# Will this change to a Trainium2 kernel pass its check?

The kernel runs 3 model parts in a row (bertl, mixerl, mpt1b) on the 8 cores of one Trainium2 chip. It is written with Tile and Bass and kept as a source tree under src/, which a build step joins into one file. The check builds it, runs it in the instruction-level simulator with the race detector on, and compares the outputs with a reference. The source before the change passes.

## The change

~~~diff
--- a/src/bertl/attention.py
+++ b/src/bertl/attention.py
@@ -62,6 +62,7 @@
         late = chain(*(inproj.project(k, w, 1, c0, 320, dve=(0, 1), bank=bank) for w, c0, bank in (("wk", 0, 7), ("wk", 320, 6), ("wq", 0, 7))))
         for i in probs.pipeline(k, (0, 1), late):
             scores.rows(k, bank=6) if i == 1 else None
+        residual.add(k, "xoA", "xoA", "r_bo")
         probs.divide(k, 0, 1)
         s.makes(k.mixed, a["mixA"])
         p = [f"p{i}" for i in range(4)]
--- a/src/bertl/residual.py
+++ b/src/bertl/residual.py
@@ -11,11 +11,10 @@
     rows, (_, _, _, pair) = GROUPS["A"][1], ROWS["A"]
     with Section(k, "start_a") as s:
         for n in range(2):
-            for i, x in enumerate(("xoA", "r_bo")):
-                mm = nc.tensor.matmul(a.pairs[pair][:rows, n, :], lhsT=a["ident"][:rows, :rows], rhs=a[x][:rows, n * 512 : (n + 1) * 512], start=i == 0, stop=False)
+            mm = nc.tensor.matmul(a.pairs[pair][:rows, n, :], lhsT=a["ident"][:rows, :rows], rhs=a["xoA"][:, n * 512 : (n + 1) * 512], start=True, stop=False)
         m = s.pe.mark(mm)
         nc.tensor.keepalive_nop([nc.tensor.lower_ap(a["wo"][:])])
-        s.ends(m, a["xoA"], a["r_bo"], a["ident"], a.pairs[pair], a["wo"])
+        s.ends(m, a["xoA"], a["ident"], a.pairs[pair], a["wo"])
 def biases(k):
     with Section(k, "biases"):
         add(k, "r_bab", "r_ba", "r_bd")
--- a/src/mixerl/channelnorm.py
+++ b/src/mixerl/channelnorm.py
@@ -37,10 +37,9 @@
         s.ends(s.pe.last(), a["n1"], a["ident"])
 def keep(k):
     a, v = k.a, k.nc.vector
-    x, (high, low) = a["x1m"], (a["kept"][:, i] for i in range(2))
+    x = a["x1m"]
     with Section(k, "keep_m") as s:
         s.dve.wait(s.dve.mark(v.tensor_tensor(out=x[:], in0=x[:], in1=a["r_bcd"][:], op=ALU.add)))
-        s.dve.wait(s.dve.mark(v.tensor_copy(out=high, in_=x[:64])))
-        m = s.dve.mark(v.tensor_tensor(out=low, in0=x[:64], in1=high, op=ALU.subtract))
+        m = s.dve.mark(v.tensor_copy(out=a["kept"][:], in_=x[:64]))
         s.ends(m, x, a["r_bcd"], a["kept"])
 
--- a/src/mixerl/finish.py
+++ b/src/mixerl/finish.py
@@ -18,8 +18,7 @@
     nc, a = k.nc, k.a
     with Section(k, "add_kept_m") as s:
         for n in range(2):
-            for i in range(2):
-                mm = nc.tensor.matmul(a.pairs[PARTS[0][2]][:64, n, :], lhsT=a["ident"][:64, :64], rhs=a["kept"][:, i, COLS[n]], start=i == 0, stop=False)
+            mm = nc.tensor.matmul(a.pairs[PARTS[0][2]][:64, n, :], lhsT=a["ident"][:64, :64], rhs=a["kept"][:, COLS[n]], start=True, stop=False)
         s.ends(s.pe.mark(mm), a["ident"], a["kept"], a.pairs[PARTS[0][2]])
 def add_first(k):
     with Section(k, "add_first_m") as s:
--- a/src/mixerl/plan.py
+++ b/src/mixerl/plan.py
@@ -17,7 +17,7 @@
     "o2": (190976, (128, 6, 128), BF, 3, 3),
     "n1": (196096, (96, 1024), BF, 3, 3),
     "y1": (196096, (96, 1024), BF, 4, 5),
-    "kept": (34816, (64, 2, 1024), BF, 4, 4),
+    "kept": (34816, (64, 1024), BF, 4, 4),
 }
 for _i, (_a, _b) in enumerate(CHUNKS):
     PLAN[f"n1T{_i}"] = (206848 + 256 * _a, (128, 8, 16 * (_b - _a)), BF, 3, 4)
--- a/src/schedule.py
+++ b/src/schedule.py
@@ -90,11 +90,12 @@
             send_part(k, link, f"rp{j}", f"part{j}", early if j < 4 else None)
         for c in range(2):
             mlp.ups(k, a["wu"], a[f"allxA{c}"], a[f"hidA{c}"], a["cols0"], bertl.COL["b_up"], c)
+            k.stream.drip(1)
         part(0, 1)
         outproj.project_b(k)
-        k.stream.drip(3)
-        part(1, 2)
-        units(2, (0, 1), 1)
+        k.stream.drip(1)
+        part(1)
+        units(2, (0, 1))
         outproj.flip_b(k)
         for name in ("A3", "B0", "B1"):
             link.gather(a["allx" + name][:], a["x1T" + name][:], "R p k t -> S p R k t")
@@ -132,7 +133,7 @@
         behind = link.group(4)
         down(k, "wd", "hidB0", 1, "part7")
         channelnorm.norm(k)
-        k.stream.drip(2)
+        k.stream.drip(3)
         down(k, "wd", "hidB1", 0, "part8")
         channelnorm.flip(k)
         for c in range(4):
@@ -158,7 +159,7 @@
         unit(0, 1)
         stores = {(1, 1): 0, (1, 3): 2, (2, 1): 4}
         for name in (*((1, m) for m in range(1, 4)), *((2, m) for m in range(4))):
-            unit(name, 1)
+            unit(name, 1, 2 * (name[0] == 2 and name[1] > 1))
             if name in stores:
                 k.stream.turn()
                 store_tiles(k, 0, stores[name], stores[name] + 2)
@@ -181,7 +182,7 @@
         for j in (4, 5):
             unit(j, 0)
             send_part(k, link, f"mrp{j}", f"mpart{j}", last)
-        k.stream.drip(7)
+        k.stream.drip(6)
         mpt1b_finish.odd_rows(k)
         secondnorm.add_up(k, "B", [6, 7, 8, 9])
         secondnorm.second_norm(k, "B")
@@ -198,7 +199,7 @@
             mlp.up(k, a.pieces(f"pwu{m // 4}0", 4), halves, a["phid"], m, None, 0, wm=m % 4, begun=started[m] if m < 2 else None, q=mpt1b.Q)
             store_tiles(k, *next(copies))
         for i, (g, n, c0, _) in enumerate(mpt1b.PIECES):
-            if i == 2:
+            if i == 0:
                 finish.finish_last(k)
                 rows_out(k, link, 1, 4, 6, a["y1"][64:96])
             if i in (3, 4):
~~~

## Review

The change touches residual.add, the kept tile, drips in schedule.py and the place of finish_last. This look opens src/schedule.py from its start: in what order do the first stream drips and sends stand before the change?

~~~text
$ cat -n src/schedule.py | sed -n '1,75p'
1	from concourse.mybir import EngineType
2	from src.bertl import config as bertl
3	from src.bertl import loads as bertl_loads
4	from src.bertl import outproj, residual, secondnorm
5	from src.bertl import plan as bertl_plan
6	from src.bertl.attention import group_a, group_b
7	from src.common import consts, gain, layout, mlp, plan, rows, stream
8	from src.common.arena import Arena, plan_of
9	from src.common.ctx import Ctx
10	from src.common.exchange import Link
11	from src.common import output
12	from src.common.section import Sems
13	from src.common.warm import warm
14	from src.mixerl import channelnorm, finish, tokenmix, tokennorm
15	from src.mixerl import config as mixerl
16	from src.mixerl import loads as mixerl_loads
17	from src.mixerl import plan as mixerl_plan
18	from src.mpt1b import config as mpt1b
19	from src.mpt1b import finish as mpt1b_finish
20	from src.mpt1b import fold, norm
21	from src.mpt1b import loads as mpt1b_loads
22	from src.mpt1b import plan as mpt1b_plan
23	def run(tc, ins, outs):
24	    k = Ctx(tc, ins, outs)
25	    k.a = Arena(tc.nc, plan_of([plan.PLAN, bertl_plan.PLAN, mixerl_plan.PLAN, mpt1b_plan.PLAN]))
26	    k.sems, k.stream = Sems(tc), stream.Stream(k)
27	    k.every = output.buffers(k)
28	    with tc.manual_schedule():
29	        tc.nc.scalar.preload_act_table_set("natural_log_exp_and_others")
30	        bertl_loads.head(k)
31	        rows.table(k, 4)
32	        consts.matrices(k)
33	        bertl_loads.value_bias(k)
34	        consts.other_heads(k)
35	        mixerl_loads.rows(k)
36	        bertl_loads.rest(k)
37	        bertl_loads.vectors(k, "vecs1", mixerl.VECS)
38	        mixerl_loads.weights(k)
39	        rows.broadcast(k, *("r_" + n for n, _ in (*bertl_loads.ROWS, *mixerl_loads.ROWS)))
40	        bertl_loads.own_rows(k)
41	        mixerl_loads.later(k)
42	        for part in ((0, 1), (0, 0), (1, 0), (1, 1)):
43	            mpt1b_loads.up(k, *part)
44	        mpt1b_loads.down(k)
45	        first_link(k)
46	        second_link(k)
47	        third_link(k)
48	        fourth_link(k)
49	def up(k, w, x, hid, m, layer, drips=0):
50	    cols, col = ("cols0", bertl.COL["b_up"]) if layer == "bertl" else ("cols1", mixerl.COL["b_c0up"])
51	    mlp.up(k, k.a[w], k.a[x], k.a[hid], m, k.a[cols], col)
52	    k.stream.drip(drips)
53	def down(k, w, hid, j, part, drips=0):
54	    mlp.down(k, k.a[w], k.a[hid], j, k.a[part])
55	    k.stream.drip(drips)
56	def send_part(k, link, dst, src, group=None):
57	    link.scatter(k.a[dst][:], k.a[src][:], "R (S q) n -> S (R q) n", group=group, S=8)
58	def rows_out(k, link, i, first, last, src):
59	    output.gather_rows(link, k.every[i][128 * first : 128 * last, :], src)
60	def store_tiles(k, i, first, last):
61	    out, src = (t[128 * first : 128 * last, :].rearrange("(a e) c -> e a c", e=16) for t in (k.outs[i], k.every[i]))
62	    output.store(k, out, src)
63	def first_link(k):
64	    a = k.a
65	    with Link(k, "attention", 5, [a[n][:] for n in ("recvA", "recvB", *(f"allxA{c}" for c in range(3)))]) as link:
66	        group_a(k)
67	        k.pid = k.nc.sync.partition_id()
68	        k.pid_both = k.nc.partition_id([EngineType.SP, EngineType.Activation])
69	        link.scatter(a["recvA"][:], a["mixA"][:], "R p S t -> S p R t")
70	        residual.start_a(k)
71	        k.stream.drip(10)
72	        group_b(k)
73	        for c in range(3):
74	            link.gather(a[f"allxA{c}"][:], a[f"x1TA{c}"][:], "R p k t -> S p R k t")
75	        link.scatter(a["recvB"][:], a["mixB"][:], "R p S t -> S p R t")
~~~

Lines 63-75 show start_a after the recvA scatter, then 10 drips, then group_b; the lines after that are not yet known. This look reads them: what do part and units do at the edited places?

~~~text
$ cat -n src/schedule.py | sed -n '76,150p'
76	        k.nc.scalar.preload_act_table_set("gelu_apprx_tanh_and_others")
77	        residual.biases(k)
78	        residual.keep(k, "A")
79	def second_link(k):
80	    a = k.a
81	    outs = [a[n][:] for n in ("allxA3", "allxB0", "allxB1", *(f"rp{j}" for j in range(6)), "ht", "ot")]
82	    with Link(k, "tokens", 10, [*outs, k.every[0][0:768, :]]) as link:
83	        def units(c, ms, drips=0):
84	            for m in ms:
85	                up(k, "wu", f"allxA{c}", f"hidA{c}", m, "bertl", drips)
86	        early = link.group(4)
87	        def part(j, drips=0):
88	            c, at = layout.chunk(j, bertl.CHUNKS)
89	            down(k, "wd", f"hidA{c}", at, f"part{j}", drips)
90	            send_part(k, link, f"rp{j}", f"part{j}", early if j < 4 else None)
91	        for c in range(2):
92	            mlp.ups(k, a["wu"], a[f"allxA{c}"], a[f"hidA{c}"], a["cols0"], bertl.COL["b_up"], c)
93	        part(0, 1)
94	        outproj.project_b(k)
95	        k.stream.drip(3)
96	        part(1, 2)
97	        units(2, (0, 1), 1)
98	        outproj.flip_b(k)
99	        for name in ("A3", "B0", "B1"):
100	            link.gather(a["allx" + name][:], a["x1T" + name][:], "R p k t -> S p R k t")
101	        consts.columns(k, "vecs1", "cols1", 6)
102	        consts.selectors(k)
103	        residual.keep(k, "B")
104	        units(2, (2, 3))
105	        for j in range(2, 5):
106	            part(j)
107	        units(3, range(4))
108	        secondnorm.add_kept(k)
109	        part(5)
110	        secondnorm.add_up(k, "A", [0, 1, 2, 3])
111	        secondnorm.add_up(k, "A", [4])
112	        gain.start_fold(k, "cwu", "cols1", mixerl.COL["b_c0"], mixerl.COL["b_c0up"], 0)
113	        secondnorm.add_up(k, "A", [5])
114	        k.stream.drip(6)
115	        secondnorm.second_norm(k, "A")
116	        tokennorm.norm(k)
117	        link.scatter(a["ht"][:], a["h"][:], "R (j q) (S c) -> S (R q) j c", hold=True, S=8, q=16)
118	        gain.finish_fold(k, "cwu", "cols1", mixerl.COL["g_c0"])
119	        for j in (0, 3):
120	            rows_out(k, link, 0, j, j + 3, a["y0A"][16 * j : 16 * j + 48])
121	        for i in range(2):
122	            for m in range(4):
123	                up(k, "wu", f"allxB{i}", f"hidB{i}", m, "bertl")
124	        down(k, "wd", "hidB0", 0, "part6")
125	        tokenmix.sums(k)
126	        tokenmix.mix(k)
127	        link.scatter(a["ot"][:], a["o2"][:], "R (S q) j c -> S (j q) (R c)", hold=True, S=8, q=16)
128	def third_link(k):
129	    a = k.a
130	    outs = (*(f"alln{c}" for c in range(4)), *(f"mrp{j}" for j in range(6)), *(f"rp{j}" for j in range(6, 10)), "palln0", "palln1")
131	    with Link(k, "channels", 11, [*(a[n][:] for n in outs), k.every[1][0:512, :]]) as link:
132	        behind = link.group(4)
133	        down(k, "wd", "hidB0", 1, "part7")
134	        channelnorm.norm(k)
135	        k.stream.drip(2)
136	        down(k, "wd", "hidB1", 0, "part8")
137	        channelnorm.flip(k)
138	        for c in range(4):
139	            link.gather(a[f"alln{c}"][:], a[f"n1T{c}"][:], "R p k t -> S p R k t")
140	        channelnorm.keep(k)
141	        down(k, "wd", "hidB1", 1, "part9")
142	        warm(k, 6, 0)
143	        early = link.group(3)
144	        folds = iter(range(16))
145	        def unit(name, n_folds, drips=0):
146	            if isinstance(name, tuple):
147	                up(k, "cwu", f"alln{name[0]}", f"mhid{name[0]}", name[1], "mixerl", drips)
148	            else:
149	                c, at = layout.chunk(name)
150	                down(k, "cwd", f"mhid{c}", at, f"mpart{name}", drips)
~~~

This look reads the rest of the file: where does finish_last stand against the PIECES loop, and where are the other drips?

~~~text
$ cat -n src/schedule.py | sed -n '151,230p'
151	                if name < 4:
152	                    send_part(k, link, f"mrp{name}", f"mpart{name}", early if name < 3 else None)
153	            for _ in range(n_folds):
154	                fold.fold(k, next(folds))
155	        for m in range(4):
156	            unit((0, m), 1)
157	        unit((1, 0), 1)
158	        unit(0, 1)
159	        stores = {(1, 1): 0, (1, 3): 2, (2, 1): 4}
160	        for name in (*((1, m) for m in range(1, 4)), *((2, m) for m in range(4))):
161	            unit(name, 1)
162	            if name in stores:
163	                k.stream.turn()
164	                store_tiles(k, 0, stores[name], stores[name] + 2)
165	        for j in range(1, 4):
166	            unit(j, 1)
167	        for j in range(6, 10):
168	            send_part(k, link, f"rp{j}", f"part{j}", behind)
169	        finish.add_kept(k)
170	        unit((3, 0), 0)
171	        finish.add_first(k)
172	        finish.finish_first(k, lambda *sums: norm.norm(k, *sums))
173	        k.stream.drip(3)
174	        for m in range(1, 4):
175	            unit((3, m), 0)
176	        norm.flip(k)
177	        for h in range(2):
178	            link.gather(a[f"palln{h}"][:], a[f"pnT{h}"][:], "R p k t -> S p R k t")
179	        rows_out(k, link, 1, 0, 4, a["y1"][0:64])
180	        last = link.group(2)
181	        for j in (4, 5):
182	            unit(j, 0)
183	            send_part(k, link, f"mrp{j}", f"mpart{j}", last)
184	        k.stream.drip(7)
185	        mpt1b_finish.odd_rows(k)
186	        secondnorm.add_up(k, "B", [6, 7, 8, 9])
187	        secondnorm.second_norm(k, "B")
188	def fourth_link(k):
189	    a = k.a
190	    assert not k.stream.waiting
191	    copies = ((i, j, j + 1) for i, j in (*((1, j) for j in range(4)), *((0, j) for j in range(6, 10)), (1, 4), (1, 5)))
192	    outs = [f"prp{i}" for i in range(len(mpt1b.PIECES))] + ["all_y2" + name for name, _, _ in mpt1b.PARTS]
193	    with Link(k, "mpt", 16, [*(a[n][:] for n in outs), k.every[0][768:1280, :], k.every[1][512:768, :]]) as link:
194	        rows_out(k, link, 0, 6, 10, a["y0B"][:])
195	        halves = [a[f"palln{h}"] for h in range(2)]
196	        started = [mlp.begin(k, a.pieces("pwu00", 4), halves, m) for m in range(2)]
197	        for m in range(8):
198	            mlp.up(k, a.pieces(f"pwu{m // 4}0", 4), halves, a["phid"], m, None, 0, wm=m % 4, begun=started[m] if m < 2 else None, q=mpt1b.Q)
199	            store_tiles(k, *next(copies))
200	        for i, (g, n, c0, _) in enumerate(mpt1b.PIECES):
201	            if i == 2:
202	                finish.finish_last(k)
203	                rows_out(k, link, 1, 4, 6, a["y1"][64:96])
204	            if i in (3, 4):
205	                store_tiles(k, *next(copies))
206	            mlp.down(k, a.pieces(f"pwd{n}", 4), a["phid"], g, a[f"ppart{i}"], c0)
207	            group = link.group(1 + (n == 0)) if n != 1 else group
208	            link.scatter(a[f"prp{i}"][:], a[f"ppart{i}"][:], "R (S x) n -> S (R x) n", group=group, S=8)
209	            for j in mpt1b.SUMS.get(i, ()):
210	                finish_piece(k, link, j)
211	def finish_piece(k, link, i):
212	    g, n, c0, w = mpt1b.PIECES[i]
213	    name, pieces, first = mpt1b.part(i)
214	    mpt1b_finish.finish(k, name, pieces, first)
215	    w, c0 = w * len(pieces), 512 * (n - len(pieces) + 1) + c0
216	    gathered = k.a["all_y2" + name][:]
217	    link.gather(gathered, k.a["y2" + name][16 * first : 16 * first + w // 8], "R (b x) c -> S (R x) (b c)", x=16)
218	    if i == len(mpt1b.PIECES) - 1:
219	        parts = [name for name, _, _ in mpt1b.PARTS]
220	        output.settle(k, [f"ppart{j}" for j in range(3, 9)] + [f"prp{j}" for j in range(9)] + ["y2" + p for p in parts[-3:]] + ["all_y2" + p for p in parts[:-1]] + [f"pwd{j}.{m}" for j in (0, 2, 3) for m in range(4)], ["sel", "power"])
221	    output.store(k, k.outs[2][128 * g : 128 * g + 128, c0 : c0 + w], gathered, act=i in (5, 7))
~~~

Net drips of the diff on these lines: the second link goes from 1+3+2+2=8 to 2+1+1=4, the third gains 1 at line 135, 4 at units (2, 2) and (2, 3), and loses 1 at line 184, so the total is kept. Hazards so far: late weight loads, lost waits, kept bytes, finish_last order. What does drip issue, and what does it wait on?

~~~text
$ cat -n src/common/stream.py | sed -n '1,70p'
1	RING = 8
2	class Stream:
3	    def __init__(self, k):
4	        self.k, self.n, self.waiting = k, 0, []
5	        self.ring, self.turn_of_ring = [k.tc.alloc_semaphore(f"load_{i}") for i in range(RING)], 0
6	        self.softs = 0
7	        self.gate_sem, self.gates = k.tc.alloc_semaphore("gate"), 0
8	    def _next(self, n=1):
9	        at = self.turn_of_ring
10	        self.turn_of_ring += n
11	        return [(at + i) % RING for i in range(n)]
12	    def _soft(self):
13	        self.softs += 1
14	        return self.k.tc.alloc_semaphore(f"load_soft{self.softs}")
15	    def _section(self, done):
16	        self.n += 1
17	        return self.k.tc.tile_critical(name=f"load{self.n}", done=done)
18	    def load(self, tensor, parts, queue=None):
19	        sem = self._soft() if queue is self.k.nc.gpsimd else self.ring[self._next()[0]]
20	        with self._section({(sem, 16 * len(parts)): [tensor[:]]}):
21	            for out, src in parts:
22	                (queue or self.k.nc.sync).dma_start(out=out, in_=src).then_inc(sem, 16)
23	    def indirect(self, tensors, start):
24	        sem = self._soft()
25	        with self._section({(sem, 16): [t[:] for t in tensors]}):
26	            start().then_inc(sem, 16)
27	    def rows(self, pairs):
28	        sem = self.ring[self._next()[0]]
29	        with self._section({(sem, 16 * len(pairs)): [t[:] for t, _ in pairs]}):
30	            for tensor, src in pairs:
31	                self.k.nc.sync.dma_start(out=tensor[0:1, :], in_=src[:].unsqueeze(0)).then_inc(sem, 16)
32	    def _pieces(self, tensor, src):
33	        kt, m = tensor.shape[1], tensor.shape[2]
34	        rows = src[:, :].rearrange("(k p) m -> p k m", p=128)
35	        step = max(1, 1024 // m)
36	        return [(tensor, tensor[:, i : i + step, :], rows[:, i : i + step, :]) for i in range(0, kt, step)]
37	    def _load(self, pieces, gate=False):
38	        k, sems, counts, done = self.k, self.ring, [0] * RING, {}
39	        with self._section(done):
40	            if gate:
41	                self._gate()
42	            for r, (tensor, out, src) in zip(self._next(len(pieces)), pieces):
43	                if counts[r]:
44	                    k.nc.sync.wait_ge(sems[r], counts[r])
45	                k.nc.sync.dma_start(out=out, in_=src).then_inc(sems[r], 16)
46	                counts[r] += 16
47	                done.setdefault((sems[r], counts[r]), []).append(tensor[:])
48	    def weight(self, tensor, src, when=None):
49	        (when or self.now)(self._pieces(tensor, src))
50	    def _gate(self):
51	        self.gates += 1
52	        self.k.nc.tensor.nop().then_inc(self.gate_sem, 1)
53	        self.k.nc.sync.wait_ge(self.gate_sem, self.gates)
54	    def turn(self):
55	        with self._section({}):
56	            self._gate()
57	    def now(self, pieces):
58	        self._load(list(pieces))
59	    def later(self, pieces):
60	        self.waiting += pieces
61	    def drip(self, n=1):
62	        if n and self.waiting:
63	            self._load(self.waiting[:n], True)
64	            del self.waiting[:n]
~~~

In src/common/stream.py lines 37-64 drip, through _load, opens a section with a gate: one tensor nop that the sync engine awaits, then n pieces. This look opens the edited residual file: what do add and start_a read and end before the change?

~~~text
$ cat -n src/bertl/residual.py | sed -n '1,50p'
1	from src.bertl.config import GROUPS, ROWS
2	from src.common import norms
3	from src.common.ctx import ALU, BF
4	from src.common.section import Section
5	def add(k, out, x, y):
6	    a, s = k.a, k.s
7	    m = s.dve.mark(k.nc.vector.tensor_tensor(out=a[out][:], in0=a[x][:], in1=a[y][: a[x].shape[0]], op=ALU.add))
8	    s.ends(m, a[out], a[x], a[y])
9	def start_a(k):
10	    nc, a = k.nc, k.a
11	    rows, (_, _, _, pair) = GROUPS["A"][1], ROWS["A"]
12	    with Section(k, "start_a") as s:
13	        for n in range(2):
14	            for i, x in enumerate(("xoA", "r_bo")):
15	                mm = nc.tensor.matmul(a.pairs[pair][:rows, n, :], lhsT=a["ident"][:rows, :rows], rhs=a[x][:rows, n * 512 : (n + 1) * 512], start=i == 0, stop=False)
16	        m = s.pe.mark(mm)
17	        nc.tensor.keepalive_nop([nc.tensor.lower_ap(a["wo"][:])])
18	        s.ends(m, a["xoA"], a["r_bo"], a["ident"], a.pairs[pair], a["wo"])
19	def biases(k):
20	    with Section(k, "biases"):
21	        add(k, "r_bab", "r_ba", "r_bd")
22	def kept(k, g):
23	    return k.a[ROWS[g][1]][: GROUPS[g][1]].bitcast(BF)[:, :1024]
24	def keep(k, g):
25	    a, v = k.a, k.nc.vector
26	    rows = GROUPS[g][1]
27	    sn, tn, i, _ = ROWS[g]
28	    mean, r = a[f"ln{i}"][:rows, 12:13], a[f"ln{i}"][:rows, 16:17]
29	    x, t = a[sn][:rows], a[tn][:rows]
30	    with Section(k, "keep" + g) as s:
31	        if g == "A":
32	            s.dve.wait(s.dve.mark(v.tensor_tensor(out=x, in0=a["nrmA"][:], in1=a["r_ga"][:rows], op=ALU.mult)))
33	            m = s.dve.mark(v.tensor_tensor(out=kept(k, g), in0=x, in1=a["r_bab"][:rows], op=ALU.add))
34	        else:
35	            s.dve.wait(norms.affine(k, s.dve, x, t, x, mean, r, a["r_ga"][:rows], a["r_bab"][:rows]))
36	            m = s.dve.mark(v.tensor_copy(out=kept(k, g), in_=x))
37	        s.ends(m, a[sn], a[tn], a["nrmA"] if g == "A" else a[f"ln{i}"], a["r_ga"], a["r_bab"])
~~~

This look opens the section and semaphore helpers: what do makes and ends of a Section order between tiles?

~~~text
$ cat -n src/common/section.py | sed -n '1,80p'
1	class Line:
2	    def __init__(self, section, eng, sem):
3	        self.section, self.eng, self.sem, self.n, self.seen = section, eng, sem, 0, {}
4	    def mark(self, inst):
5	        inst.then_inc(self.sem, 1)
6	        self.n += 1
7	        self.section.order.append((self.sem, self.n))
8	        return self, self.n
9	    def wait(self, *marks):
10	        for m in marks:
11	            if isinstance(m, list):
12	                self.wait(*m)
13	            elif m is not None and m[0].section is self.section and self.seen.get(m[0], 0) < m[1]:
14	                self.eng.wait_ge(m[0].sem, m[1])
15	                self.seen[m[0]] = m[1]
16	    def last(self):
17	        return (self, self.n) if self.n else None
18	class Sems:
19	    def __init__(self, tc):
20	        names = ("pe", "act", "dve", "pool")
21	        self.sets = [{n: tc.alloc_semaphore(f"{n}_{i}") for n in names} for i in range(3)]
22	        self.turn = 0
23	    def take(self):
24	        self.turn += 1
25	        return self.sets[self.turn % len(self.sets)]
26	class Section:
27	    def __init__(self, k, name):
28	        self.k, self.name = k, name
29	    def __enter__(self):
30	        nc, sems = self.k.nc, self.k.sems.take()
31	        self.pe = Line(self, nc.tensor, sems["pe"])
32	        self.act = Line(self, nc.scalar, sems["act"])
33	        self.dve = Line(self, nc.vector, sems["dve"])
34	        self.pool = Line(self, nc.gpsimd, sems["pool"])
35	        self.done, self.sole, self.rest, self.order = {}, set(), [], []
36	        self.k.s = self
37	        self.guard = self.k.tc.tile_critical(name=self.name, done=self.done)
38	        self.guard.__enter__()
39	        return self
40	    def ends(self, mark, *tensors):
41	        if mark[0].section is self:
42	            self.rest.append((mark, tensors))
43	    def makes(self, mark, *tensors):
44	        self.sole.add((mark[0], mark[1]))
45	        self._list(mark, tensors)
46	    def _list(self, mark, tensors):
47	        self.done.setdefault((mark[0].sem, mark[1]), []).extend(t[:] for t in tensors)
48	    def __exit__(self, *exc):
49	        if exc[0] is None:
50	            for (line, n), tensors in self.rest:
51	                if (line, n) in self.sole:
52	                    if (line, line.n) in self.sole:
53	                        line.wait(line.last())
54	                        line.mark(line.eng.nop())
55	                    n = next(i for i in range(n, line.n + 1) if (line, i) not in self.sole)
56	                self._list((line, n), tensors)
57	            for line in (self.pe, self.act, self.dve, self.pool):
58	                if line.n:
59	                    self.done.setdefault((line.sem, line.n), [])
60	            done = {key: self.done[key] for key in self.order if key in self.done}
61	            self.done.clear()
62	            self.done.update(done)
63	        return self.guard.__exit__(*exc)
~~~

The addition to xoA has ends with its own mark. Cumulative pieces are 24 old and 20 new after line 114. Which pieces are queued by later in mpt1b, in which order?

~~~text
$ cat -n src/mpt1b/loads.py | sed -n '1,50p'
1	def _block(k, name, src, row, col):
2	    for i, w in enumerate(k.a.pieces(name, 4)):
3	        r = row + 256 * i
4	        yield w, w[:], src[r : r + 256, col : col + 512].rearrange("(k p) m -> p k m", p=128)
5	def _up(k, h, i):
6	    return _block(k, f"pwu{h}{i}", k.ins["mpt1b_w_up"], 1024 * i, 512 * h)
7	def up(k, h, i):
8	    k.stream.later(_up(k, h, i))
9	def down(k):
10	    for i in (1, 2, 0, 3):
11	        k.stream.later(_block(k, f"pwd{i}", k.ins["mpt1b_w_down"], 0, 512 * i))
~~~

Queue order is cwd, pwu01, 00, 10, 11, pwd1, 2, 0, 3, since line 42 of src/schedule.py lists (0, 1) before (0, 0). This look opens the mixerl plan: which bytes does kept span from 34816?

~~~text
$ cat -n src/mixerl/plan.py | sed -n '1,70p'
1	from src.common.ctx import BF, F32
2	from src.common.layout import CHUNKS
3	PLAN = {
4	    "wtu": (6144, (128, 6, 512), BF, 0, 3),
5	    "wtd": (12288, (128, 4, 768), BF, 0, 3),
6	    "cwu": (18432, (128, 8, 512), BF, 0, 4),
7	    "cwd": (26624, (128, 4, 1024), BF, 0, 4),
8	    "r_gt": (79872, (128, 128), BF, 0, 4),
9	    "r_bt": (81920, (128, 128), BF, 0, 4),
10	    "wsum": (608, (128, 4), F32, 2, 3),
11	    "r_bcd": (83968, (96, 1024), BF, 0, 4),
12	    "ht": (4544, (128, 6, 128), BF, 1, 3),
13	    "ot": (194048, (96, 1024), BF, 1, 3),
14	    "x1m": (174592, (96, 1024), F32, 3, 4),
15	    "h": (187904, (96, 1024), BF, 3, 3),
16	    "h1": (189952, (128, 4, 128), BF, 3, 3),
17	    "o2": (190976, (128, 6, 128), BF, 3, 3),
18	    "n1": (196096, (96, 1024), BF, 3, 3),
19	    "y1": (196096, (96, 1024), BF, 4, 5),
20	    "kept": (34816, (64, 2, 1024), BF, 4, 4),
21	}
22	for _i, (_a, _b) in enumerate(CHUNKS):
23	    PLAN[f"n1T{_i}"] = (206848 + 256 * _a, (128, 8, 16 * (_b - _a)), BF, 3, 4)
24	    PLAN[f"alln{_i}"] = (88576 + 2048 * _a, (128, 8, 8, 16 * (_b - _a)), BF, 3, 4)
25	    PLAN[f"mhid{_i}"] = (109056 + 1024 * _a, (128, 4, _b - _a, 128), BF, 4, 4)
26	for _j, _at in enumerate((67584, 69632, 71680, 77824, 133632, 135680)):
27	    PLAN[f"mpart{_j}"] = (115200 + 2048 * _j, (128, 1024), BF, 4, 4)
28	    PLAN[f"mrp{_j}"] = (_at, (128, 1024), BF, 4, 4)
~~~

kept now spans [34816, 36864), inside its old bytes. This look opens the mpt1b plan: where do the dripped weights lie, and in which phases?

~~~text
$ cat -n src/mpt1b/plan.py | sed -n '1,70p'
1	from src.common.ctx import BF, F32
2	from src.mpt1b.config import PARTS, PIECES
3	PLAN = {
4	    "odd": (6144, (128, 2, 128), BF, 4, 5),
5	    "fold0": (137728, (128, 512), F32, 4, 4),
6	    "fold1": (139776, (128, 512), F32, 4, 4),
7	    "phid": (96768, (128, 8, 2, 128), BF, 5, 5),
8	    "pn": (117248, (96, 1024), BF, 5, 5),
9	}
10	for _n, _at, _first in (("00", 145920, 1), ("01", 179200, 1), ("10", 154112, 2), ("11", 162304, 2)):
11	    for _i in range(4):
12	        PLAN[f"pwu{_n}.{_i}"] = (_at + 2048 * _i, (128, 2, 512), BF, _first, 5)
13	for _i, (_at, _first) in enumerate(((187904, 4), (198144, 3), (51200, 4), (59392, 4))):
14	    for _j in range(4):
15	        PLAN[f"pwd{_i}.{_j}"] = (_at + 2048 * _j, (128, 2, 512), BF, _first, 5)
16	for _i in range(2):
17	    PLAN[f"palln{_i}"] = (127488 + 2048 * _i, (128, 8, 4, 32), BF, 4, 5)
18	    PLAN[f"pnT{_i}"] = (119296 + 256 * _i, (128, 4, 32), BF, 5, 5)
19	for _i, (_, _, _c0, _w) in enumerate(PIECES):
20	    _at = 1024 * (_i - (_c0 > 0)) + 2 * _c0
21	    PLAN[f"prp{_i}"] = (100864 + _at, (128, _w), BF, 5, 5)
22	    PLAN[f"ppart{_i}"] = (109056 + _at, (128, _w), BF, 5, 5)
23	_at = 10240
24	for _j, (_n, _pieces, _) in enumerate(PARTS):
25	    _w = sum(PIECES[_i][3] for _i in _pieces)
26	    PLAN["all_y2" + _n] = (_at, (128, _w), BF, 5, 5)
27	    PLAN["y2" + _n] = (67584 + 256 * _j, (128, 128), BF, 5, 5)
28	    _at += 2 * _w
~~~

The order is cwd 1-4, pwu01 5-8, pwu00 9-12, pwu10 13-16, pwu11 17-20, pwd1 21-24, pwd2 25-28, pwd0 29-32, pwd3 33-36. The new order holds pwd0.1 (piece 30, [189952, 192000)) at line 173. This look opens the bertl plan: where do xoA and r_bo lie, and what lies at the bytes of the dripped weights?

~~~text
$ cat -n src/bertl/plan.py | sed -n '1,80p'
1	from src.bertl.config import CHUNKS
2	from src.common.ctx import BF, F32
3	PLAN = {
4	    "part": (4384, (128, 10, 2, 2), F32, 0, 1),
5	    "bv": (4544, (128, 128), BF, 0, 0),
6	    "neg": (4800, (128, 10, 2), F32, 0, 0),
7	    "wo": (34816, (128, 8, 1024), BF, 0, 2),
8	    "wu": (51200, (128, 8, 512), BF, 0, 3),
9	    "wd": (59392, (128, 4, 1024), BF, 0, 3),
10	    "recvA": (86016, (128, 8, 80), BF, 0, 1),
11	    "recvB": (87296, (128, 8, 80), BF, 0, 2),
12	    "y0B": (86016, (64, 1024), BF, 4, 5),
13	    "xT0": (129536, (128, 8, 640), BF, 0, 0),
14	    "xT1": (139776, (128, 8, 640), BF, 0, 0),
15	    "s": (133632, (128, 1024), F32, 1, 3),
16	    "t": (137728, (128, 1024), F32, 1, 3),
17	    "s2": (141824, (128, 1024), F32, 1, 4),
18	    "t2": (170496, (128, 1024), F32, 2, 4),
19	    "wq": (150016, (128, 8, 128), BF, 0, 0),
20	    "wk": (152064, (128, 8, 128), BF, 0, 0),
21	    "wv": (154112, (128, 8, 128), BF, 0, 0),
22	    "q0": (156160, (128, 1280), BF, 0, 1),
23	    "q1": (158720, (128, 1280), BF, 0, 1),
24	    "k0": (161280, (128, 1280), BF, 0, 1),
25	    "k1": (163840, (128, 1280), BF, 0, 1),
26	    "v": (168960, (128, 10, 256), BF, 0, 1),
27	    "nm": (174080, (128, 10, 128), BF, 0, 1),
28	    "mixA": (176640, (128, 8, 80), BF, 0, 1),
29	    "mixB": (177920, (128, 8, 80), BF, 0, 1),
30	    "xbB": (187904, (80, 1024), F32, 0, 2),
31	    "xoA": (202240, (80, 1024), BF, 0, 1),
32	    "xoB": (204288, (80, 1024), BF, 0, 1),
33	    "nrmB": (192000, (80, 1024), BF, 1, 2),
34	    "nrmA": (196096, (80, 1024), BF, 1, 2),
35	    "r_bab": (198144, (96, 1024), F32, 0, 2),
36	    "y0A": (209408, (96, 1024), BF, 2, 4),
37	}
38	for _i, _n in enumerate(("bo", "ga", "ba", "gm", "bm", "bd")):
39	    PLAN["r_" + _n] = (67584 + 2048 * _i, (96, 1024), BF, 0, 4 if _n in ("gm", "bm") else 2)
40	for _i, (_a, _b) in enumerate(CHUNKS):
41	    PLAN[f"x1TA{_i}"] = (206336 + 256 * _a, (128, 8, 16 * (_b - _a)), BF, 1, 1) if _a < 5 else (178176, (128, 8, 16), BF, 2, 2)
42	    PLAN[f"allxA{_i}"] = (88576 + 2048 * _a, (128, 8, 8, 16 * (_b - _a)), BF, 0, 2)
43	    PLAN[f"hidA{_i}"] = (203264 + 1024 * _a, (128, 4, _b - _a, 128), BF, 2, 2)
44	for _i in range(2):
45	    PLAN[f"x1TB{_i}"] = (202240 + 512 * _i, (128, 8, 32), BF, 2, 2)
46	    PLAN[f"allxB{_i}"] = (100864 + 4096 * _i, (128, 8, 8, 32), BF, 0, 3)
47	    PLAN[f"hidB{_i}"] = (38912 + 2048 * _i, (128, 4, 2, 128), BF, 3, 3)
48	for _i in range(4):
49	    PLAN[f"p{_i}"] = (109056 + 2048 * _i, (128, 2, 512), BF, 1, 1)
50	for _i, _n in enumerate(("ls", "rec")):
51	    PLAN[_n] = (117248 + 2048 * _i, (128, 512), F32, 1, 1)
52	    PLAN[_n + "1"] = (166400 + 1024 * _i, (128, 256), F32, 1, 1)
53	for _j in range(10):
54	    PLAN[f"x{_j}"] = (109056 + 2048 * _j, (128, 1024), BF, 0, 0)
55	for _j in range(6):
56	    PLAN[f"part{_j}"] = (109056 + 2048 * _j, (128, 1024), BF, 2, 3)
57	    PLAN[f"rp{_j}"] = (121344 + 2048 * _j, (128, 1024), BF, 1, 3)
58	for _j in range(4):
59	    PLAN[f"part{6 + _j}"] = (43008 + 2048 * _j, (128, 1024), BF, 3, 4)
60	    PLAN[f"rp{6 + _j}"] = (100864 + 2048 * _j, (128, 1024), BF, 4, 4)
~~~

This look opens the finish file: what do add_kept and finish_last read, wait on and mark?

~~~text
$ cat -n src/mixerl/finish.py | sed -n '1,80p'
1	from src.common.consts import window
2	from src.common.ctx import ALU
3	from src.common.section import Section
4	PARTS = ((range(0, 4), slice(0, 64), 2), (range(4, 6), slice(64, 96), 2))
5	COLS = [slice(n * 512, (n + 1) * 512) for n in range(2)]
6	def _add_up(k, part, js, start):
7	    nc, a, s = k.nc, k.a, k.s
8	    tiles, rows, pair = PARTS[part]
9	    for j in js:
10	        marks = []
11	        for n in range(2):
12	            bank, rhs = a.pairs[pair][rows, n, :], a[f"mrp{j}"][:, COLS[n]]
13	            mm = nc.tensor.matmul(bank, lhsT=window(a["sel"], j, rows), rhs=rhs, start=start and j == tiles[0], stop=j == tiles[-1])
14	            marks.append(s.pe.mark(mm) if j == js[-1] else None)
15	    s.ends(marks[1], a["sel"], *(a[f"mrp{j}"] for j in js))
16	    return marks
17	def add_kept(k):
18	    nc, a = k.nc, k.a
19	    with Section(k, "add_kept_m") as s:
20	        for n in range(2):
21	            for i in range(2):
22	                mm = nc.tensor.matmul(a.pairs[PARTS[0][2]][:64, n, :], lhsT=a["ident"][:64, :64], rhs=a["kept"][:, i, COLS[n]], start=i == 0, stop=False)
23	        s.ends(s.pe.mark(mm), a["ident"], a["kept"], a.pairs[PARTS[0][2]])
24	def add_first(k):
25	    with Section(k, "add_first_m") as s:
26	        s.ends(_add_up(k, 0, range(3), False)[1], k.a.pairs[PARTS[0][2]])
27	def finish_first(k, then):
28	    nc, a = k.nc, k.a
29	    pair = a.pairs[PARTS[0][2]]
30	    with Section(k, "finish_m0") as s:
31	        banks, made = [pair[:64, n, :] for n in range(2)], _add_up(k, 0, range(3, 4), False)
32	        def copy(n, *after):
33	            s.act.wait(*after)
34	            return s.act.mark(nc.scalar.copy(out=a["y1"][:64, COLS[n]], in_=banks[n]))
35	        then(banks, made, copy)
36	        s.makes(s.act.last(), a["y1"])
37	        s.ends(s.act.last(), pair)
38	def finish_last(k):
39	    nc, a = k.nc, k.a
40	    _, rows, pair = PARTS[1]
41	    with Section(k, "finish_m1") as s:
42	        made = _add_up(k, 1, PARTS[1][0], True)
43	        for n in range(2):
44	            s.dve.wait(made[n])
45	            m = s.dve.mark(nc.vector.tensor_tensor(out=a["y1"][rows, COLS[n]], in0=a.pairs[pair][rows, n, :], in1=a["x1m"][rows, COLS[n]], op=ALU.add))
46	        s.makes(m, a["y1"])
47	        s.ends(m, a["x1m"], a.pairs[pair])
~~~

finish_last uses pair 2 and now comes before PIECES 0 and 1. This look reads bertl config: is GROUPS A eighty rows, as rhs xoA[:, ...] now needs?

~~~text
$ cat -n src/bertl/config.py | sed -n '1,20p'
1	TILES = 10
2	BLOCK = 5
3	GROUPS = {"A": ((0, 1, 2, 3, 4), 80), "B": ((6, 7, 8, 9, 5), 80)}
4	NORM2 = {"A": (range(6), 96), "B": (range(6, 10), 64)}
5	CHUNKS = ((0, 1), (1, 3), (3, 5), (5, 6))
6	EPS = 1e-5
7	VECS = (("bertl_b_q", 1), ("bertl_b_k", 1), ("bertl_b_up", 4), ("bertl_g_a", 8), ("bertl_b_a", 8))
8	COL = {"b_q": 0, "b_k": 1, "b_up": 2, "g_a": 6, "b_a": 14}
9	ROWS = {"A": ("s", "t", 0, 3), "B": ("s2", "t2", 1, 2)}
10	SUMS = 3
~~~

GROUPS A has 80 rows, so xoA[:, ...] matches. The tolerance was not seen, so the cost of the two bfloat16 roundings stays open. Does the changed kernel pass?

## Verdict

1. The change sums xoA and r_bo on DVE in place, keeps one bfloat16 half of x1m, moves drips and puts finish_last at iteration 0.
2. xoA: start_a read both tiles before. Now attention writes xoA, and residual.add lists it with its DVE mark in the section's done, ahead of the start_a matmul. GROUPS A has 80 rows, so shapes agree.
3. kept shrinks to [34816, 36864) inside its old bytes; writer, reader and plan agree.
4. Drips: old 10+8+6+2+3+7=36, new 10+4+6+3+4+3+6=36, so the assertion at line 190 holds. After line 114 twenty pieces are out, the cwd and pwu pieces, before the folds.
5. Earlier pieces: 11 and 12 are pwu00.2 and pwu00.3, at the bytes of wq and wk of the first link; 13 overlaps wv of the first link; 27 lies over wu, last read at line 123; 30 lies over h1 and o2 of phase 3. Each gate nop follows earlier tensor work, so no cycle is seen.
6. finish_last: it lists pair 2 and x1m with its mark, and add_kept and finish_first list pair 2 too. The y1 send still precedes stores (1,4) and (1,5).
7. The heaviest risk is precision: two extra bfloat16 roundings. The tolerance was not seen, so this is open; group B's kept rows use one rounding too, so wrong values are unlikely.

Forecast: passes.

## The check

~~~text
tile_stack_bertl_mixerl_mpt1b.py: 41 modules, 1645 lines
Relative error of output 0 in the simulator: 3.665e-03
Relative error of output 1 in the simulator: 5.349e-03
Relative error of output 2 in the simulator: 6.154e-03
1 passed
~~~

## What the pass rests on

The check passed, with relative errors 3.665e-03, 5.349e-03 and 6.154e-03, which settles the precision question left open. The rewritten keep in src/mixerl/channelnorm.py copies x1m right behind the addition that writes it. Do the docs say whether two instructions of one engine can race without a wait between them?

~~~text
$ grep -rnE 'same engine.*(race|wait|pipelin)|(race|RaceCondition).*same engine|race detector' docs
(library or docs, not printed)
~~~

This look reads the changed src/mixerl/channelnorm.py: which wait stands between the addition and the copy, and what does the section end on?

~~~text
$ cat -n src/mixerl/channelnorm.py | sed -n '1,46p'
1	from src.common import norms
2	from src.common.ctx import ALU
3	from src.common.flip import flip_rows
4	from src.common.layout import CHUNKS, Q
5	from src.common.section import Section
6	from src.common.warm import idle
7	from src.mixerl.config import EPS
8	def norm(k):
9	    nc, a = k.nc, k.a
10	    ln, pair = a["ln5"], a.pairs[3]
11	    with Section(k, "channel_norm") as s:
12	        c, full = [slice(n * 512, (n + 1) * 512) for n in range(2)], []
13	        for x, last in (("y0A", False), ("ot", True)):
14	            for n in range(2):
15	                full.append(s.pe.mark(nc.tensor.matmul(pair[:96, n, :], lhsT=a["ident"][:96, :96], rhs=a[x][:, c[n]], start=not last, stop=last)))
16	            idle(k, a.bank(4), 0 if last else 4)
17	        marks = [norms.half_stats(k, ln, n, pair[:96, n, :], full[2 + n]) for n in range(2)]
18	        kept = []
19	        for n in range(2):
20	            s.act.wait(marks[n])
21	            kept.append(s.act.mark(nc.scalar.copy(out=a["x1m"][:, c[n]], in_=pair[:96, n, :])))
22	        mean, r, _, p = norms.moments(k, ln, 96, EPS, *marks)
23	        for n in range(2):
24	            m = norms.center(k, s.dve, a["n1"][:, c[n]], a["x1m"][:, c[n]], mean, r, p, kept[n])
25	        s.ends(full[3], a["ot"], a["y0A"], a["ident"], a["ones"], a.pairs[2])
26	        s.ends(kept[1], pair)
27	        s.ends(m, ln, a["n1"], a["x1m"])
28	def flip(k):
29	    a = k.a
30	    parts = [(slice(Q * first, Q * last), a[f"n1T{i}"][:]) for i, (first, last) in enumerate(CHUNKS)]
31	    with Section(k, "flip_c") as s:
32	        marks = flip_rows(k, a["n1"][:], 96, 3, parts)
33	        for i in range(len(CHUNKS)):
34	            for m in marks[i]:
35	                s.makes(m, a[f"n1T{i}"])
36	                s.ends(m, a.pairs[3])
37	        s.ends(s.pe.last(), a["n1"], a["ident"])
38	def keep(k):
39	    a, v = k.a, k.nc.vector
40	    x = a["x1m"]
41	    with Section(k, "keep_m") as s:
42	        s.dve.wait(s.dve.mark(v.tensor_tensor(out=x[:], in0=x[:], in1=a["r_bcd"][:], op=ALU.add)))
43	        m = s.dve.mark(v.tensor_copy(out=a["kept"][:], in_=x[:64]))
44	        s.ends(m, x, a["r_bcd"], a["kept"])
~~~

02-tile.md line 118 says that Tile puts no waits between the instructions of a section's body, also where they run on one engine. Lines 42-43 of src/mixerl/channelnorm.py hold the wait in question. Does the kernel fail with the mark kept and the wait gone?

In keep_m (src/mixerl/channelnorm.py lines 42-43) the addition writes x1m on DVE and the copy reads x1m[:64] into kept. Tile adds no waits between instructions of a section body, so s.dve.wait on the addition's mark orders the copy behind that write. The changed kernel takes the residual of rows 0 to 63 from this single copy. Without the wait the mark and the done counts stay the same, but DVE may read x1m while the addition is still writing it, and the race detector should report that pair.

~~~diff
--- a/src/mixerl/channelnorm.py
+++ b/src/mixerl/channelnorm.py
@@ -39,7 +39,7 @@
     a, v = k.a, k.nc.vector
     x = a["x1m"]
     with Section(k, "keep_m") as s:
-        s.dve.wait(s.dve.mark(v.tensor_tensor(out=x[:], in0=x[:], in1=a["r_bcd"][:], op=ALU.add)))
+        s.dve.mark(v.tensor_tensor(out=x[:], in0=x[:], in1=a["r_bcd"][:], op=ALU.add))
         m = s.dve.mark(v.tensor_copy(out=a["kept"][:], in_=x[:64]))
         s.ends(m, x, a["r_bcd"], a["kept"])
 
~~~

The build should succeed; the simulator's race detector should stop the run with a RaceCondition on x1m between the DVE tensor_tensor write at line 42 and the DVE tensor_copy read at line 43 of src/mixerl/channelnorm.py.

~~~text
tile_stack_bertl_mixerl_mpt1b.py: 41 modules, 1645 lines
E   concourse.bass_interp.WorkerRaceCondition: Worker process crashed during simulation: 1 (exit code 1), 2 (exit code 1), 3 (exit code 1), 4 (exit code 1), 5 (exit code 1), 6 (exit code 1), 7 (exit code 1), 8 (exit code 1)
E   Worker 1 raised bass_rust.RaceCondition: Single-core race (core 0)
E   READ(timed_kernel/x1m_2242) without proper synchronization with prior op WRITE(timed_kernel/x1m_2242) which is DVE instruction #141, but this READ is only synchronized with DVE instructions through #140.
E   Prior Instruction I-2340 : DVE TensorTensor wait:S[pool_1]>=10 out=[dt.float32@timed_kernel/x1m_2242_set:[[1024, 96], [1, 1024]]] in=[dt.float32@timed_kernel/x1m_2242_set:[[1024, 96], [1, 1024]], dt.bfloat16@timed_kernel/r_bcd_236_set:[[1024, 96], [1, 1024]]] op=AluOpType.add  update:S[dve_2]++1 layer=timed_kernel
E   Current Instruction I-2342 : DVE TensorCopy out=[dt.bfloat16@timed_kernel/kept_2341_set:[[1024, 64], [1, 1024]]] in=[dt.float32@timed_kernel/x1m_2242_set:[[1024, 64], [1, 1024]]]  update:S[dve_2]++1 layer=timed_kernel
E   Prior WRITE AP: PhysicalAccessPattern(ap=[[1024, 96], [1, 1024]], offset=0, dtype=dt.float32, dynamic_ap_info=None, memref='timed_kernel/x1m_2242', memsetref='timed_kernel/x1m_2242_set', shape_register=None, bass_ap=None)
E   Current READ AP: PhysicalAccessPattern(ap=[[1024, 64], [1, 1024]], offset=0, dtype=dt.float32, dynamic_ap_info=None, memref='timed_kernel/x1m_2242', memsetref='timed_kernel/x1m_2242_set', shape_register=None, bass_ap=None)
E   Shadow view of prior WRITE:1413
E   Shadow view of current READ:1415
E   Prior Instruction Traceback:
E     File "test_sim_stack_bertl_mixerl_mpt1b.py", line 1161, in test_tile_stack_bertl_mixerl_mpt1b
E       _rtest()
E     File "test_sim_stack_bertl_mixerl_mpt1b.py", line 867, in test_tile_stack_bertl_mixerl_mpt1b
E       _ret = tile_stack_bertl_mixerl_mpt1b_kernel(tc, ins, outs)
E     File "src/main.py:6, in tile_stack_bertl_mixerl_mpt1b_kernel
E       schedule__run(tc, ins, outs)
E     File "src/schedule.py:47, in schedule__run
E       schedule__third_link(k)
E     File "src/schedule.py:141, in schedule__third_link
E       mixerl_channelnorm__keep(k)
E     File "src/mixerl/channelnorm.py:42, in mixerl_channelnorm__keep
E       s.dve.mark(v.tensor_tensor(out=x[:], in0=x[:], in1=a["r_bcd"][:], op=common_ctx__ALU.add))
E   Current Instruction Traceback:
E     File "test_sim_stack_bertl_mixerl_mpt1b.py", line 1161, in test_tile_stack_bertl_mixerl_mpt1b
E       _rtest()
E     File "test_sim_stack_bertl_mixerl_mpt1b.py", line 867, in test_tile_stack_bertl_mixerl_mpt1b
E       _ret = tile_stack_bertl_mixerl_mpt1b_kernel(tc, ins, outs)
E     File "src/main.py:6, in tile_stack_bertl_mixerl_mpt1b_kernel
E       schedule__run(tc, ins, outs)
E     File "src/schedule.py:47, in schedule__run
E       schedule__third_link(k)
E     File "src/schedule.py:141, in schedule__third_link
E       mixerl_channelnorm__keep(k)
E     File "src/mixerl/channelnorm.py:43, in mixerl_channelnorm__keep
E       m = s.dve.mark(v.tensor_copy(out=a["kept"][:], in_=x[:64]))
E   caused by RuntimeError: in instruction I-2342: OpDebugInfo(OpDebugInfoData { op_name: None, tensorizer_id: None, filename: Some("tile_stack_bertl_mixerl_mpt1b.py"), lineno: Some(1139), bass_funcname: Some("mixerl_channelnorm__keep"), kernel_name: Some("test_tile_stack_bertl_mixerl_mpt1b:timed_kernel"), 
E   (The other workers' errors are in this exception's `raised`, and on stderr.)
1 failed
~~~

## Why

The changed kernel passed, with relative errors 3.665e-03, 5.349e-03 and 6.154e-03. In keep_m of src/mixerl/channelnorm.py the addition writes x1m on DVE and marks it, and s.dve.wait on that mark stands before the tensor_copy of x1m[:64] into kept. Taking away that wait alone, with the mark kept, ended in a RaceCondition on x1m between the TensorTensor write of line 42 and the TensorCopy read of line 43. The runs do not isolate the moved drips, the addition into xoA, the smaller kept tile or the earlier finish_last; they passed together. In these runs the copy of x1m[:64] held where DVE waited for the mark of the addition to x1m, and raced where the mark stood without the wait.

Read before the verdict: src/schedule.py:1-75, src/schedule.py:76-150, src/schedule.py:151-230, src/common/stream.py:1-70, src/bertl/residual.py:1-50, src/common/section.py:1-80, src/mpt1b/loads.py:1-50, src/mixerl/plan.py:1-70, src/mpt1b/plan.py:1-70, src/bertl/plan.py:1-80, src/mixerl/finish.py:1-80, src/bertl/config.py:1-20.
